# Will this change to a Trainium2 kernel pass its check?

The kernel runs 3 model parts in a row (siglip, confl, internlm) on the 8 cores of one Trainium2 chip. It is written with Tile and Bass and kept as a source tree under src/, which a build step joins into one file. The check builds it, runs it in the instruction-level simulator with the race detector on, and compares the outputs with a reference. The source before the change passes.

## The change

~~~diff
--- a/src/common/outputs.py
+++ b/src/common/outputs.py
@@ -4,10 +4,9 @@
         out = full[256 * h : 256 * h + 256, w * g : w * g + w].rearrange("(u r i) w -> r u i w", u=2, r=8)
         part = src[32 * g : 32 * g + 32, :].rearrange_multi_partition("(u i) w -> u i w", u=2)
         nc.gpsimd.remote_dma_broadcast_einops(out, part, remote_sem=sem, local_sem=s.sent, repeat="R u i w -> S R u i w")
-def send_blocks(nc, s, full, src, sem):
-    out = full.rearrange("(r i) (q w) -> r i q w", r=8, q=8)
+def send_blocks(nc, s, every, src, sem):
     part = src.rearrange_multi_partition("(q i) w -> q i w", q=8)
-    nc.gpsimd.remote_dma_broadcast_einops(out, part, remote_sem=sem, local_sem=s.sent, repeat="R q i w -> S R i q w")
+    nc.gpsimd.remote_dma_broadcast_einops(every, part, remote_sem=sem, local_sem=s.sent, repeat="R q i w -> S (R i) q w")
 def store(eng, out, full):
     view = lambda t: t.rearrange("(p r) c -> p (r c)", p=128)
     eng.dma_start(out=view(out), in_=view(full))
--- a/src/common/plan.py
+++ b/src/common/plan.py
@@ -23,6 +23,7 @@
                 ("recv0", [128, 2, 1152], BF), ("recv1", [128, 2, 1152], BF), ("hid0", [128, 5, 256], BF), ("hid1", [128, 5, 256], BF))
     yield chain(22528, 50176, ("h1", [128, 9, 512], BF), ("xnat", [128, 4, 1152], BF), ("xn1_0", [128, 1152], BF), ("xn1_1", [128, 1152], BF),
                 ("st1", [128, 4, 3, 6], F), ("mv1", [128, 4, 2], F), ("nx1", [128, 2, 2], F), ("nw1", [128, 2, 2, 2], F), ("x64", [64, 1152], BF))
+    yield chain(50176, 55296, ("y2all", [128, 8, 256], BF))
     yield chain(55296, 67776, ("qT", [128, 2, 512], BF), ("kT", [128, 2, 512], BF), ("V", [128, 4, 144], BF), ("P", [128, 3, 512], BF),
                 ("PT", [128, 2, 512], BF), ("mixT", [128, 2, 512], BF), ("sm", [128, 4, 4], F))
     yield chain(67776, 86272, ("cs", [128, 2, 4, 32], BF), ("cexp", [128, 8, 128], BF), ("cosT", [128, 512], BF), ("sinT", [128, 512], BF), ("swap", [128, 128], BF),
@@ -42,6 +43,6 @@
     yield chain(128480, 144864, ("iw_qkv", [128, 16, 512], BF))
     yield chain(175584, SLAB, ("kTc", [128, 128, 128], BF), ("ics", [128, 2, 64], BF))
     yield chain(55296, 67776, ("rowS", [1, 5632], BF))
-    yield chain(191968, 208352, ("rowT", [1, 1920], BF))
+    yield chain(191968, 208352, ("rowT", [1, 1920], BF), ("sg_qkv", [128, 3, 9, 144], BF))
     yield chain(86272, 94464, ("normS", [128, 2, 288], BF), ("normL", [128, 8, 256], BF))
 
--- a/src/schedule.py
+++ b/src/schedule.py
@@ -16,8 +16,8 @@
 ACT = mybir.ActivationFunctionType
 BF = mybir.dt.bfloat16
 TAIL = "junk hI it1 it2 rot vN snew qb qI sT im isum iP iPb idiag iPT hall1 ident ident32 ics iw_qkv kTc xown recv0 sel selg brow st mv tot nw tmp0 normO gsum y1_0 y1_1"
-LAST = "vN idiag iPT v0 v1 v2 v3 mixI iw_o part0 recv0 perm y1_1 sel y2"
-LATER = "y2 mixI y1_0 hI it1 it2 rot vN snew qb qI sT im isum iP iPb idiag iPT".split()
+LAST = "vN idiag iPT v0 v1 v2 v3 mixI iw_o part0 recv0 perm y1_1 sel y2 y2all"
+LATER = "y2 y2all mixI y1_0 hI it1 it2 rot vN snew qb qI sT im isum iP iPb idiag iPT".split()
 def prologue(nc, a, s, stream, ins, vs, vc, vt):
     splan.vectors(vs, ins)
     vectors.load(nc.scalar, vs, a["rowS"], s.vec_in)
@@ -163,7 +163,7 @@
         a.place(table)
     s, stream = Sems(tc), Stream(tc)
     vs, vc, vt = vectors.Vectors(), vectors.Columns(), vectors.Vectors()
-    full = [nc.dram_tensor(f"full{i}", list(o.shape), BF) for i, o in enumerate(outs)]
+    full = [nc.dram_tensor(f"full{i}", list(o.shape), BF) for i, o in enumerate(outs[0:2])]
     with tc.tile_critical(name="blocks", done={(s.fin, 1): a.listed(None, range(8), LATER) + [full[0][:, :]]}):
         prologue(nc, a, s, stream, ins, vs, vc, vt)
         later_loads(nc, a, s, stream, ins)
@@ -178,13 +178,13 @@
             nc.sync.wait_ge(sem, n)
         nc.sync.nop().then_inc(s.fin1, 1)
     outputs.store(nc.sync, outs[1], full[1])
-    with tc.tile_critical(name="last", done={(s.fin2, 1): a.listed(LAST, (0, 1, 2, 3, 5, 6)) + [full[2][:, :]]}):
+    with tc.tile_critical(name="last", done={(s.fin2, 1): a.listed(LAST, (0, 1, 2, 3, 5, 6))}):
         mix.values(nc, a, s, stream)
         mix.project(nc, a, s, stream)
         mix.collect(nc, a, s, 7)
-        outputs.send_blocks(nc, s, full[2], a["y2"][:, :], s.last)
+        outputs.send_blocks(nc, s, a["y2all"][:, :, :], a["y2"][:, :], s.last)
         nc.gpsimd.wait_ge(s.sent, 16 * (1 + 24 + 12 + 16 + 1 + 1))
         nc.gpsimd.wait_ge(s.last, 16)
         nc.gpsimd.nop().then_inc(s.fin2, 1)
-    outputs.store(nc.sync, outs[2], full[2])
+    nc.sync.dma_start(out=outs[2][:, :], in_=a["y2all"][:, :, :].rearrange("p q w -> p (q w)"))
 
--- a/src/siglip/layer.py
+++ b/src/siglip/layer.py
@@ -4,23 +4,23 @@
 from src.siglip.config import D, DH, EPS, FF, K, W
 ACT = mybir.ActivationFunctionType
 def start(nc, a, s, stream, rows, finish):
-    qkv.fold(nc, a, s, stream)
     for pair in range(2):
         for j in range(2):
             entry.statistics(nc, a, 2 * pair + j, stream.at(plan.X0 + 2 * pair + j))
         entry.normalize(nc, a, s, pair)
         if pair == 0:
-            qkv.scale(nc, a, s, 0)
+            qkv.scale(nc, a, s, stream, 0)
         for j in range(2):
             entry.turn(nc, a, s, 2 * pair + j)
             entry.keep(nc, a, s, 2 * pair + j)
         if pair == 0:
-            qkv.scale_k(nc, a, s)
+            qkv.scale_k(nc, a, s, stream)
             finish()
-            qkv.biases(nc, a, s, rows)
         else:
-            qkv.scale(nc, a, s, 2)
+            qkv.scale(nc, a, s, stream, 2)
         qkv.keys(nc, a, s, pair)
+    qkv.fold(nc, a, s)
+    qkv.biases(nc, a, s, rows)
     qkv.keep(nc, a, s)
     qkv.values(nc, a, s)
     entry.residual(nc, a, s)
--- a/src/siglip/qkv.py
+++ b/src/siglip/qkv.py
@@ -4,36 +4,33 @@
 ALU = mybir.AluOpType
 ACT = mybir.ActivationFunctionType
 BANKS = (4, 7, 5, 6)
-def fold(nc, a, s, stream):
-    t, w, ps, bias = nc.tensor, a["sw_qkv"], a.f32(4, 6), a["biasA"]
+def fold(nc, a, s):
+    t, w, ps, bias = nc.tensor, a["sw_qkv"], a.f32(0, 6), a["biasA"]
     t.wait_ge(s.col_act, 1)
     for i in range(3):
-        t.wait_ge(*stream.at(plan.WQ + i))
         for hd in range(HEADS):
             out = ps[0:DH, 2 * i + hd : 2 * i + hd + 1]
             for c in range(K):
                 x = t.matmul(out, w[:, i, c, hd * DH : hd * DH + DH], bias[:, c : c + 1], start=c == 0, stop=c == K - 1, skip_group_check=True)
-        x.then_inc(s.fold_pe, 1)
-def scale(nc, a, s, i):
-    w = a["sw_qkv"][:, i, :, :]
+    x.then_inc(s.fold_pe, 1)
+def scale(nc, a, s, stream, i):
     nc.vector.wait_ge(s.col_act, 1)
-    nc.vector.wait_ge(s.fold_pe, i + 1)
-    nc.vector.tensor_tensor(w, w, a["gainA"][:, :].unsqueeze(2).broadcast_to([128, K, QKV]), ALU.mult).then_inc(s.fold_w, 1)
-def scale_k(nc, a, s):
-    nc.scalar.wait_ge(s.fold_pe, 2)
+    nc.vector.wait_ge(*stream.at(plan.WQ + i))
+    gain = a["gainA"][:, :].unsqueeze(2).broadcast_to([128, K, QKV])
+    nc.vector.tensor_tensor(a["sg_qkv"][:, i, :, :], a["sw_qkv"][:, i, :, :], gain, ALU.mult).then_inc(s.fold_w, 1)
+def scale_k(nc, a, s, stream):
+    nc.scalar.wait_ge(s.col_act, 1)
+    nc.scalar.wait_ge(*stream.at(plan.WK))
     for c in range(K):
-        w = a["sw_qkv"][:, 1, c, :]
-        x = nc.scalar.activation(w, w, ACT.Copy, scale=a["gainA"][:, c : c + 1])
+        x = nc.scalar.activation(a["sg_qkv"][:, 1, c, :], a["sw_qkv"][:, 1, c, :], ACT.Copy, scale=a["gainA"][:, c : c + 1])
     x.then_inc(s.fold_k, 1)
 def biases(nc, a, s, rows):
-    nc.vector.wait_ge(s.fold_pe, 3)
-    nc.vector.tensor_tensor(a["qkvb"][0:DH, :], a.f32(4, 6)[0:DH, :], rows[0:DH, 0:6], ALU.add).then_inc(s.fold_dve, 1)
+    nc.vector.wait_ge(s.fold_pe, 1)
+    nc.vector.tensor_tensor(a["qkvb"][0:DH, :], a.f32(0, 6)[0:DH, :], rows[0:DH, 0:6], ALU.add).then_inc(s.fold_dve, 1)
 def keys(nc, a, s, h):
-    t, h1, w = nc.tensor, a["h1"], a["sw_qkv"]
+    t, h1, w = nc.tensor, a["h1"], a["sg_qkv"]
     t.wait_ge(s.n1_act, 2 * h + 2)
     t.wait_ge(s.n1_evd, 2 * h + 2)
-    if not h:
-        t.wait_ge(s.fold_dve, 1)
     for g in range(4):
         i, hd = g // 2, g % 2
         t.wait_ge(*((s.fold_w, 1), (s.fold_k, 1))[i])
@@ -46,14 +43,16 @@
         i, hd = g // 2, g % 2
         ps, b = a.f32(BANKS[g])[0:DH, :], a["qkvb"][0:DH, g : g + 1]
         if i:
+            nc.scalar.wait_ge(s.fold_dve, 1)
             nc.scalar.wait_ge(s.qk_pe, 5 + g)
             nc.scalar.activation(a["kT"][0:DH, hd, :], ps, ACT.Identity, bias=b).then_inc(s.qk_act, 1)
         else:
             nc.vector.wait_ge(s.qk_pe, 5 + g)
             nc.vector.tensor_scalar(a["qT"][0:DH, hd, :], ps, b, SCALE, ALU.add, ALU.mult).then_inc(s.qk_dve, 1)
 def values(nc, a, s):
-    t, h1, w = nc.tensor, a["h1"], a["sw_qkv"]
+    t, h1, w = nc.tensor, a["h1"], a["sg_qkv"]
     t.wait_ge(s.fold_w, 2)
+    t.wait_ge(s.fold_dve, 1)
     for u in range(4):
         ps = a.f32(u, QKV)
         for c in range(K):
~~~

## Review

The change moves qkv folding after the keys and adds sg_qkv and y2all to the placement plan. How does src/common/plan.py place its chains, and which tiles overlap the two new ones?

~~~text
$ cat -n src/common/plan.py | sed -n '1,60p'
1	from concourse import mybir
2	BF, F = mybir.dt.bfloat16, mybir.dt.float32
3	SLAB = 208896
4	def chain(o, end, *items):
5	    out = {}
6	    for name, shape, dtype in items:
7	        n = 4 if dtype == F else 2
8	        for s in shape[1:]:
9	            n *= s
10	        out[name] = (o, shape, dtype)
11	        o += -(-n // 32) * 32
12	    assert o <= end, (items[0][0], o, end)
13	    return out
14	def tables():
15	    yield chain(0, 2176, ("ident", [128, 128], BF), ("sel", [128, 2, 32], BF), ("gsum", [128, 128], F), ("selg", [4, 128], BF), ("perm", [128, 128], BF),
16	                ("fold", [128, 32], F), ("ident32", [128, 128], F), ("junk", [128, 8], F))
17	    yield chain(2176, 11072, ("biasA", [128, 9], BF), ("gainA", [128, 9], F), ("colC", [128, 96], BF), ("vecS", [128, 64], F), ("vecC", [128, 96], F), ("taps", [128, 15], F),
18	                ("brow", [4, 8, 288], BF), ("qkvb", [128, 6], F))
19	    yield chain(11072, 22528, ("xown", [128, 2, 288], F), ("xn0", [128, 288], BF), ("xn1", [128, 288], BF), ("tmp0", [128, 288], F), ("tmp1", [128, 288], F),
20	                ("normO", [128, 2, 256], BF), ("hsend0", [128, 288], BF), ("hsend1", [128, 288], BF), ("st", [128, 2, 6], F),
21	                ("mv", [128, 2, 2], F), ("tot", [128, 2, 4], F), ("nw", [128, 2, 2, 4], F), ("y0_0", [128, 288], BF), ("y0_1", [128, 288], BF), ("y1_0", [128, 256], BF), ("y1_1", [128, 256], BF), ("y2", [128, 256], BF))
22	    yield chain(22528, 55296, ("hall0", [128, 8, 288], BF), ("hall1", [128, 8, 288], BF), ("part0", [128, 2, 1152], BF), ("part1", [128, 2, 1152], BF),
23	                ("recv0", [128, 2, 1152], BF), ("recv1", [128, 2, 1152], BF), ("hid0", [128, 5, 256], BF), ("hid1", [128, 5, 256], BF))
24	    yield chain(22528, 50176, ("h1", [128, 9, 512], BF), ("xnat", [128, 4, 1152], BF), ("xn1_0", [128, 1152], BF), ("xn1_1", [128, 1152], BF),
25	                ("st1", [128, 4, 3, 6], F), ("mv1", [128, 4, 2], F), ("nx1", [128, 2, 2], F), ("nw1", [128, 2, 2, 2], F), ("x64", [64, 1152], BF))
26	    yield chain(55296, 67776, ("qT", [128, 2, 512], BF), ("kT", [128, 2, 512], BF), ("V", [128, 4, 144], BF), ("P", [128, 3, 512], BF),
27	                ("PT", [128, 2, 512], BF), ("mixT", [128, 2, 512], BF), ("sm", [128, 4, 4], F))
28	    yield chain(67776, 86272, ("cs", [128, 2, 4, 32], BF), ("cexp", [128, 8, 128], BF), ("cosT", [128, 512], BF), ("sinT", [128, 512], BF), ("swap", [128, 128], BF),
29	                ("diag", [128, 15, 128], BF), ("uT", [128, 526], BF), ("qraw", [128, 512], BF), ("kraw", [128, 512], BF), ("vraw", [128, 2, 256], BF), ("rt", [128, 2, 256], F),
30	                ("sig", [128, 2, 256], F), ("cst", [128, 4, 6], F), ("cmv", [128, 4, 2], F), ("csq", [128, 2, 4], F), ("ctot", [128, 2, 4], F), ("cstall", [128, 8, 8], F), ("cn", [128, 4, 128], BF))
31	    yield chain(67776, 86272, ("hI", [128, 8, 128], BF), ("it1", [128, 384], F), ("it2", [128, 384], F), ("rot", [128, 384], F), ("vN", [128, 128], BF),
32	                ("snew", [128, 2], F), ("qb", [128, 256], BF), ("qI", [128, 128, 2], BF), ("sT", [128, 256], F), ("im", [128, 4], F), ("isum", [128, 8], F),
33	                ("iP", [128, 2, 128], F), ("iPb", [128, 2, 128], BF), ("idiag", [128, 2, 128], BF), ("iPT", [128, 128, 2], BF), ("mixI", [128, 256], BF))
34	    yield chain(77536, 86272, ("rowL", [4, 10, 256], BF))
35	    yield chain(94880, 128480, ("sw_qkv", [128, 3, 9, 144], BF), ("sw_o", [72, 2, 1152], BF), ("sw_up", [128, 9, 538], BF), ("sw_down", [128, 5, 1152], BF))
36	    yield chain(94464, 102656, ("v0", [128, 32, 128], BF))
37	    yield chain(144864, 153056, ("v1", [128, 32, 128], BF))
38	    yield chain(102656, 110848, ("iw_o", [128, 2, 2048], BF))
39	    yield chain(112096, 128480, ("v2", [128, 32, 128], BF), ("v3", [128, 32, 128], BF))
40	    yield chain(128480, 175584, ("cw_f1up", [128, 8, 512], BF), ("cw_f1down", [128, 4, 1024], BF), ("cw_qkv", [128, 3, 8, 128], BF), ("cw_o", [128, 1, 1024], BF),
41	                ("cw_pw1", [128, 2, 8, 128], BF), ("cw_pw2", [128, 1, 1024], BF), ("cw_f2up", [128, 8, 512], BF), ("cw_f2down", [128, 4, 1024], BF))
42	    yield chain(128480, 144864, ("iw_qkv", [128, 16, 512], BF))
43	    yield chain(175584, SLAB, ("kTc", [128, 128, 128], BF), ("ics", [128, 2, 64], BF))
44	    yield chain(55296, 67776, ("rowS", [1, 5632], BF))
45	    yield chain(191968, 208352, ("rowT", [1, 1920], BF))
46	    yield chain(86272, 94464, ("normS", [128, 2, 288], BF), ("normL", [128, 8, 256], BF))
~~~

The chains carry fixed byte offsets. kTc (line 43) spans 175584+128*128*2 = 208352; the changed line 45 puts sg_qkv at 191968+1920*2 = 195808 to 195808+3*9*144*2 = 203584, inside kTc. Which order do loads and phases have in src/schedule.py?

~~~text
$ cat -n src/schedule.py | sed -n '1,80p'
1	from concourse import mybir
2	from src.common import consts, outputs, own, plan, vectors
3	from src.common.arena import Arena
4	from src.common.sems import Sems
5	from src.common.stream import Stream
6	from src.common.warm import table, warm
7	from src.confl import attn, chain, conv, ff, tables
8	from src.confl import plan as cplan
9	from src.confl import qkv as cqkv
10	from src.internlm import keys, mix, scores, spread
11	from src.internlm import plan as iplan
12	from src.internlm import qkv as iqkv
13	from src.siglip import entry
14	from src.siglip import layer as siglip
15	from src.siglip import plan as splan
16	ACT = mybir.ActivationFunctionType
17	BF = mybir.dt.bfloat16
18	TAIL = "junk hI it1 it2 rot vN snew qb qI sT im isum iP iPb idiag iPT hall1 ident ident32 ics iw_qkv kTc xown recv0 sel selg brow st mv tot nw tmp0 normO gsum y1_0 y1_1"
19	LAST = "vN idiag iPT v0 v1 v2 v3 mixI iw_o part0 recv0 perm y1_1 sel y2"
20	LATER = "y2 mixI y1_0 hI it1 it2 rot vN snew qb qI sT im isum iP iPb idiag iPT".split()
21	def prologue(nc, a, s, stream, ins, vs, vc, vt):
22	    splan.vectors(vs, ins)
23	    vectors.load(nc.scalar, vs, a["rowS"], s.vec_in)
24	    splan.load(nc, a, stream, ins)
25	    consts.make(nc, a, s)
26	    splan.load_rest(nc, a, stream, ins)
27	    pid = nc.sync.partition_id()
28	    cplan.load(nc, a, stream, ins, pid)
29	    cplan.vectors(vc, vt, ins, pid)
30	    iplan.vectors(vc, ins)
31	    vectors.load(nc.sync, vt, a["rowT"], s.vec_in3)
32	    vectors.load_columns(nc.sync, vc, a["colC"], s.vec_in2)
33	    iplan.keys(nc, a, stream, ins, 0)
34	    nc.tensor.wait_ge(s.con_dve, 1)
35	    ps, loaded = a.f32(7, vs.w), (s.vec_in, 16 * len(vs.loads))
36	    vectors.columns(nc, a, vs, a["rowS"], ps, loaded, s.vec_pe, slice(0, 18))
37	    nc.scalar.wait_ge(s.vec_pe, 1)
38	    nc.scalar.copy(a["biasA"][:, :], ps[:, 0:9])
39	    nc.scalar.copy(a["gainA"][:, :], ps[:, 9:18]).then_inc(s.col_act, 1)
40	    entry.residual_load(nc, a, s, ins, nc.gpsimd.partition_id())
41	    nc.tensor.wait_ge(s.col_act, 1)
42	    vectors.columns(nc, a, vs, a["rowS"], ps, loaded, s.vec_pe, slice(18, None))
43	def later_loads(nc, a, s, stream, ins):
44	    nc.sync.wait_ge(s.gat[1], 48)
45	    nc.sync.wait_ge(s.vec_pe, 3)
46	    iplan.keys(nc, a, stream, ins, 1)
47	    iplan.weights(nc, a, stream, ins)
48	    iplan.last(nc, a, stream, ins)
49	    nc.sync.wait_ge(s.dn_pe, 40)
50	    nc.sync.wait_ge(s.gat[1], 64)
51	    iplan.values(nc, a, stream, ins)
52	def blocks(nc, a, s, stream, vs, vc, vt, full):
53	    S, C = (lambda n: a["vecS"][:, vs.col[n] :]), (lambda n: a["vecC"][:, vc.col[n] :])
54	    C1 = lambda n: C(n)[:, 0:1]
55	    key = lambda c: keys.chunk(nc, a, s, stream, c, (4, 7))
56	    got = lambda h, k, row, factor: chain.collect(nc, a, s, h, k, cplan.ROW[row][1], factor, stream.at(cplan.ROW[row][0]))
57	    take = lambda h: chain.handover(nc, a, s, h, 1, 288, stream.at(splan.BD))
58	    go = lambda h, k, n: chain.settle(nc, a, s, h, k, n)
59	    out = lambda h, k: own.launch(nc, a, s, h, k, 256)
60	    def finish():
61	        vectors.keep(nc, a.f32(7, vs.w), a["vecS"][:, 0 : vs.w], (s.vec_pe, 2), s.vec_dve)
62	        for eng in (nc.scalar, nc.vector, nc.tensor):
63	            eng.wait_ge(s.vec_dve, 1)
64	    siglip.start(nc, a, s, stream, S("b_q"), finish)
65	    siglip.mixes(nc, a, s, stream)
66	    table(nc, a, ACT.Gelu_apprx_tanh, 0)
67	    sgo = lambda h: siglip.settle(nc, a, s, h)
68	    up_bias = a["vecS"][:, vs.col["b_up"] : vs.col["b_up"] + 4], S("b_up_t")
69	    siglip.up(nc, a, s, stream, 0, up_bias, {1: lambda: siglip.collect(nc, a, s, stream, 1), 2: lambda: sgo(1), 4: lambda: own.launch(nc, a, s, 1, 0, 288)})
70	    nc.tensor.wait_ge(s.at_x, 4)
71	    vectors.columns(nc, a, vt, a["rowT"], a.f32(4, 15), (s.vec_in3, 16), s.vec_pe)
72	    vectors.keep(nc, a.f32(4, 15), a["taps"][:, :], (s.vec_pe, 3), s.vec_dve)
73	    vectors.keep(nc, a["colC"][:, 0 : vc.w], a["vecC"][:, 0 : vc.w], (s.vec_in2, 16 * len(vc.loads)), s.vec_dve)
74	    for eng in (nc.scalar, nc.vector):
75	        eng.wait_ge(s.vec_dve, 3)
76	    tables.expand(nc, a, s, stream, a["taps"])
77	    siglip.down(nc, a, s, stream, 0, {})
78	    nc.tensor.wait_ge(s.vec_dve, 3)
79	    tables.norms(nc, a, s, stream)
80	    nc.vector.wait_ge(s.tab_act, 7)
~~~

The kTc loads called in src/schedule.py come in two parts: iplan.keys with argument 0 at line 33 of the prologue, and iplan.keys with 1 at line 46 behind waits on s.gat[1] at 48 and s.vec_pe at 3. Which slices of kTc does each write, on which queue?

~~~text
$ cat -n src/internlm/plan.py | sed -n '1,60p'
1	KEYS = 42
2	W = KEYS + 8
3	WO, ICOS, ISIN = range(W + 6, W + 9)
4	VALS = W + 9
5	KB, VB = 16, 32
6	def vectors(vec, ins):
7	    for t in range(2):
8	        vec.add(f"ilm_g{t}", ins["internlm_g_a"][1024 * t : 1024 * t + 1024], 8)
9	def keys(nc, a, stream, ins, part):
10	    src = ins["internlm_k_past"].rearrange("b k s e -> s (b k) e")
11	    for c in range(4 * part, 4 * part + 4):
12	        stream.load(nc.sync, KEYS + c, a["kTc"][:, KB * c : KB * c + KB, :], src[:, KB * c : KB * c + KB, :])
13	def values(nc, a, stream, ins):
14	    src = ins["internlm_v_past"].rearrange("b k s e -> s (b k) e")
15	    for c in range(4):
16	        stream.load(nc.sync, VALS + c, a[f"v{c}"][:, :, :], src[:, VB * c : VB * c + VB, :])
17	def weights(nc, a, stream, ins):
18	    lo, i = 0, W
19	    for n in ("w_q", "w_k", "w_v"):
20	        w = ins[f"internlm_{n}"]
21	        for t in range(2):
22	            out = a["iw_qkv"][:, 8 * t : 8 * t + 8, lo : lo + w.shape[1]]
23	            stream.load(nc.sync, i, out, w[1024 * t : 1024 * t + 1024, :].rearrange("(p c) n -> p c n", c=8))
24	            i += 1
25	        lo += w.shape[1]
26	def last(nc, a, stream, ins):
27	    stream.load(nc.sync, WO, a["iw_o"][:, :, :], ins["internlm_w_o"].rearrange("(g p) n -> p g n", p=128))
28	    for i, n in ((ICOS, "cos"), (ISIN, "sin")):
29	        stream.load(nc.sync, i, a["ics"][:, i - ICOS, :], ins[f"internlm_{n}"].broadcast_to([128, 64]))
~~~

The change rewrites src/siglip/qkv.py, whose unchanged remainder is not shown in full by the diff. What are the keys, keep and values functions before the change, and which semaphores and banks do they use?

~~~text
$ cat -n src/siglip/qkv.py | sed -n '1,75p'
1	from concourse import mybir
2	from src.siglip import plan
3	from src.siglip.config import DH, HEADS, K, QKV, SCALE
4	ALU = mybir.AluOpType
5	ACT = mybir.ActivationFunctionType
6	BANKS = (4, 7, 5, 6)
7	def fold(nc, a, s, stream):
8	    t, w, ps, bias = nc.tensor, a["sw_qkv"], a.f32(4, 6), a["biasA"]
9	    t.wait_ge(s.col_act, 1)
10	    for i in range(3):
11	        t.wait_ge(*stream.at(plan.WQ + i))
12	        for hd in range(HEADS):
13	            out = ps[0:DH, 2 * i + hd : 2 * i + hd + 1]
14	            for c in range(K):
15	                x = t.matmul(out, w[:, i, c, hd * DH : hd * DH + DH], bias[:, c : c + 1], start=c == 0, stop=c == K - 1, skip_group_check=True)
16	        x.then_inc(s.fold_pe, 1)
17	def scale(nc, a, s, i):
18	    w = a["sw_qkv"][:, i, :, :]
19	    nc.vector.wait_ge(s.col_act, 1)
20	    nc.vector.wait_ge(s.fold_pe, i + 1)
21	    nc.vector.tensor_tensor(w, w, a["gainA"][:, :].unsqueeze(2).broadcast_to([128, K, QKV]), ALU.mult).then_inc(s.fold_w, 1)
22	def scale_k(nc, a, s):
23	    nc.scalar.wait_ge(s.fold_pe, 2)
24	    for c in range(K):
25	        w = a["sw_qkv"][:, 1, c, :]
26	        x = nc.scalar.activation(w, w, ACT.Copy, scale=a["gainA"][:, c : c + 1])
27	    x.then_inc(s.fold_k, 1)
28	def biases(nc, a, s, rows):
29	    nc.vector.wait_ge(s.fold_pe, 3)
30	    nc.vector.tensor_tensor(a["qkvb"][0:DH, :], a.f32(4, 6)[0:DH, :], rows[0:DH, 0:6], ALU.add).then_inc(s.fold_dve, 1)
31	def keys(nc, a, s, h):
32	    t, h1, w = nc.tensor, a["h1"], a["sw_qkv"]
33	    t.wait_ge(s.n1_act, 2 * h + 2)
34	    t.wait_ge(s.n1_evd, 2 * h + 2)
35	    if not h:
36	        t.wait_ge(s.fold_dve, 1)
37	    for g in range(4):
38	        i, hd = g // 2, g % 2
39	        t.wait_ge(*((s.fold_w, 1), (s.fold_k, 1))[i])
40	        ps = a.f32(BANKS[g])[0:DH, h * 256 : h * 256 + 256]
41	        for c in range(K):
42	            x = t.matmul(ps, w[:, i, c, hd * DH : hd * DH + DH], h1[:, c, h * 256 : h * 256 + 256], start=c == 0, stop=c == K - 1, skip_group_check=True)
43	        x.then_inc(s.qk_pe, 1)
44	def keep(nc, a, s):
45	    for g in range(4):
46	        i, hd = g // 2, g % 2
47	        ps, b = a.f32(BANKS[g])[0:DH, :], a["qkvb"][0:DH, g : g + 1]
48	        if i:
49	            nc.scalar.wait_ge(s.qk_pe, 5 + g)
50	            nc.scalar.activation(a["kT"][0:DH, hd, :], ps, ACT.Identity, bias=b).then_inc(s.qk_act, 1)
51	        else:
52	            nc.vector.wait_ge(s.qk_pe, 5 + g)
53	            nc.vector.tensor_scalar(a["qT"][0:DH, hd, :], ps, b, SCALE, ALU.add, ALU.mult).then_inc(s.qk_dve, 1)
54	def values(nc, a, s):
55	    t, h1, w = nc.tensor, a["h1"], a["sw_qkv"]
56	    t.wait_ge(s.fold_w, 2)
57	    for u in range(4):
58	        ps = a.f32(u, QKV)
59	        for c in range(K):
60	            x = t.matmul(ps, h1[:, c, u * 128 : u * 128 + 128], w[:, 2, c, :], start=c == 0, stop=c == K - 1)
61	        x.then_inc(s.v_pe, 1)
62	        eng, sem = ((nc.scalar, s.v_act), (nc.vector, s.v_dve))[u % 2]
63	        eng.wait_ge(s.v_pe, u + 1)
64	        (eng.tensor_copy if u % 2 else eng.copy)(a["V"][:, u, 0:QKV], ps).then_inc(sem, 1)
~~~

The start function in src/siglip/layer.py changes the order of fold, scale, finish and biases. What do its remaining functions do after start?

~~~text
$ cat -n src/siglip/layer.py | sed -n '1,75p'
1	from concourse import mybir
2	from src.common import attention, exchange, mlp, own, vectors
3	from src.siglip import entry, plan, qkv
4	from src.siglip.config import D, DH, EPS, FF, K, W
5	ACT = mybir.ActivationFunctionType
6	def start(nc, a, s, stream, rows, finish):
7	    qkv.fold(nc, a, s, stream)
8	    for pair in range(2):
9	        for j in range(2):
10	            entry.statistics(nc, a, 2 * pair + j, stream.at(plan.X0 + 2 * pair + j))
11	        entry.normalize(nc, a, s, pair)
12	        if pair == 0:
13	            qkv.scale(nc, a, s, 0)
14	        for j in range(2):
15	            entry.turn(nc, a, s, 2 * pair + j)
16	            entry.keep(nc, a, s, 2 * pair + j)
17	        if pair == 0:
18	            qkv.scale_k(nc, a, s)
19	            finish()
20	            qkv.biases(nc, a, s, rows)
21	        else:
22	            qkv.scale(nc, a, s, 2)
23	        qkv.keys(nc, a, s, pair)
24	    qkv.keep(nc, a, s)
25	    qkv.values(nc, a, s)
26	    entry.residual(nc, a, s)
27	def mixes(nc, a, s, stream):
28	    q = lambda hd, t: a["qT"][0:DH, hd, t * 128 : t * 128 + 128]
29	    k = lambda hd: a["kT"][0:DH, hd, :]
30	    v = lambda c, hd: a["V"][:, c, hd * DH : hd * DH + DH]
31	    mix = lambda hd, h: a["mixT"][0:DH, hd, h * 256 : h * 256 + 256]
32	    bias = lambda hd: a["qkvb"][0:DH, 4 + hd : 5 + hd]
33	    for sem in (s.qk_dve, s.qk_act, s.v_act, s.v_dve):
34	        nc.tensor.wait_ge(sem, 2)
35	    nc.gpsimd.wait_ge(s.v_pe, 4)
36	    exchange.credit(nc, s, s.free, *(a[n][:] for n in ("recv0", "recv1", "hall0", "hall1")))
37	    nc.gpsimd.wait_ge(s.free, exchange.ARRIVE)
38	    nc.vector.wait_ge(s.res_act, 2)
39	    nc.tensor.wait_ge(s.res_act, 2)
40	    vectors.spread(nc, a, (4, 7), a["brow"][:, 2:4, :], a["normS"], (stream.at(plan.GM), stream.at(plan.BM)), (s.tab_pe, 0), (s.tab_act, 0))
41	    nc.tensor.wait_ge(s.tab_act, 2)
42	    nc.vector.wait_ge(s.tab_act, 2)
43	    piece = lambda q: lambda: project(nc, a, s, stream, 0, {}, range(2 * q, 2 * q + 2))
44	    hooks = {5: piece(0), 6: piece(1), 7: piece(2), 8: lambda: collect(nc, a, s, stream, 0)}
45	    attention.run(nc, a, s, 0, q, k, v, mix, bias, DH, 0, hooks)
46	    project(nc, a, s, stream, 1, {0: lambda: settle(nc, a, s, 0), "last": lambda: own.launch(nc, a, s, 0, 0, W)})
47	def project(nc, a, s, stream, h, hooks, only=range(6)):
48	    lhs = lambda m, u: a["mixT"][0:DH, m, h * 256 + u * 128 : h * 256 + u * 128 + 128]
49	    ready = [(s.at_x, 2 * h + 1), (s.at_x, 2 * h + 2)]
50	    mlp.down(nc, a, s, h, (6 * h, 3 * h, 3 * h), D, lhs, [DH, DH], a["sw_o"], ready, stream.at(plan.WO), True, hooks, only)
51	def settle(nc, a, s, h):
52	    own.average(nc, a, s, h, 0)
53	    own.normalize(nc, a, s, h, 0, W, EPS, a["normS"][:, 0, :], a["normS"][:, 1, :])
54	def up(nc, a, s, stream, h, bias, hooks):
55	    cols = a["sw_up"][:, :, 0:512].rearrange("p c (q m) -> p c m q", m=4)
56	    w = lambda c, m: cols[:, c, m, :] if m < 4 else a["sw_up"][:, c, 512:538]
57	    mlp.up(nc, a, s, h, 5 * h, K, w, FF, ACT.Gelu_apprx_tanh, lambda m: bias[0][:, m : m + 1] if m < 4 else bias[1][:, 0:1], 1, stream.at(plan.UP), hooks)
58	def down(nc, a, s, stream, h, hooks):
59	    lhs = lambda m, u: a[f"hid{h}"][0 : FF[m], m, u * 128 : u * 128 + 128]
60	    ready = [(s.up_act, 5 * h + m + 1) for m in range(5)]
61	    nc.tensor.wait_ge(*stream.at(plan.DOWN_T))
62	    mlp.down(nc, a, s, h, (12 + 6 * h, 6 + 6 * h, 6), D, lhs, FF, a["sw_down"], ready, stream.at(plan.DOWN), False, hooks)
63	def collect(nc, a, s, stream, h):
64	    own.total(nc, a, s, h, 0, W, a["brow"][:, 0, 0:W], stream.at(plan.BO))
65	    own.update(nc, a, s, h, 0, W)
~~~

The statistics and turn steps belong to src/siglip/entry.py, whose PSUM banks matter because the changed fold writes bank 0 after them. Which banks and semaphores do normalize, turn, keep and residual use?

~~~text
$ cat -n src/siglip/entry.py | sed -n '1,75p'
1	from concourse import bass, mybir
2	from src.common.rsqrt import rsqrt
3	from src.siglip import plan
4	from src.siglip.config import EPS, K, W
5	ALU = mybir.AluOpType
6	CUT = 5
7	def statistics(nc, a, t, loaded):
8	    v, x, st = nc.vector, a["xnat"][:, t, :], a["st1"][:, t, :, :]
9	    v.wait_ge(*loaded)
10	    for i in range(3):
11	        v.bn_stats(st[:, i, :], x[:, i * 384 : i * 384 + 384])
12	    v.drain()
13	    v.bn_aggr(a["mv1"][:, t, :], st)
14	def normalize(nc, a, s, pair):
15	    v, mv, nx = nc.vector, a["mv1"], a["nx1"][:, pair, :]
16	    v.drain()
17	    v.tensor_scalar(nx, mv[:, 2 * pair : 2 * pair + 2, 1], -1.0, -EPS, ALU.mult, ALU.add)
18	    r = rsqrt(v, nx, a["nw1"][:, pair, :, :])
19	    v.drain()
20	    for j in range(2):
21	        t = 2 * pair + j
22	        if pair:
23	            v.wait_ge(s.n1_pe, 2 * j + 2)
24	        v.tensor_scalar(a[f"xn1_{j}"][:, :], a["xnat"][:, t, :], mv[:, t, 0:1], r[:, j : j + 1], ALU.subtract, ALU.mult).then_inc(s.n1_dve, 1)
25	def turn(nc, a, s, t):
26	    p, xn = nc.tensor, a[f"xn1_{t % 2}"][:, :].rearrange("r (p c) -> r c p", c=K)
27	    p.wait_ge(s.n1_dve, t + 1)
28	    for first, last, b, sem in ((0, CUT, 0, s.n1_act), (CUT, K, 2, s.n1_evd)):
29	        if t > 1:
30	            p.wait_ge(sem, t - 1)
31	        for c in range(first, last):
32	            o = (c - first) * 128
33	            i = p.transpose(a.b16(b + t % 2)[:, o : o + 128], xn[:, c, :], a["ident"][:, :])
34	        i.then_inc(s.n1_pe, 1)
35	def keep(nc, a, s, t):
36	    out = a["h1"][:, :, t * 128 : t * 128 + 128]
37	    view = lambda b, n: a.b16(b + t % 2)[:, 0 : n * 128].rearrange("p (c t) -> p c t", c=n)
38	    nc.scalar.wait_ge(s.n1_pe, 2 * t + 1)
39	    nc.scalar.copy(out[:, 0:CUT, :], view(0, CUT)).then_inc(s.n1_act, 1)
40	    nc.vector.wait_ge(s.n1_pe, 2 * t + 2)
41	    nc.vector.tensor_copy(out[:, CUT:K, :], view(2, K - CUT)).then_inc(s.n1_evd, 1)
42	def residual_load(nc, a, s, ins, pid):
43	    for t in range(4):
44	        nc.gpsimd.dma_start(out=a["x64"][16 * t : 16 * t + 16, :], in_=ins["siglip_x"][bass.ds(pid * 16 + 128 * t, 16), :]).then_inc(s.res_in, 16)
45	def residual(nc, a, s):
46	    nc.tensor.wait_ge(s.res_in, 64)
47	    nc.tensor.wait_ge(s.qk_act, 2)
48	    for h in range(2):
49	        ps, r = a.f32(5 + h, W), slice(32 * h, 32 * h + 32)
50	        for g in range(4):
51	            i = nc.tensor.matmul(ps[32 * g : 32 * g + 32, :], a["ident"][r, r], a["x64"][r, W * g : W * g + W], start=True, stop=True, skip_group_check=True)
52	        i.then_inc(s.res_pe, 1)
53	        nc.scalar.wait_ge(s.res_pe, h + 1)
54	        nc.scalar.copy(a["xown"][:, h, 0:W], ps).then_inc(s.res_act, 1)
~~~

Hazards now named: PE fold reads sw_qkv slot 2 with no stream wait; DVE keep reads qkvb after DVE biases without drain; kTc load over sg_qkv; bank 0 reuse. In which order does src/siglip/plan.py load WQ, WK, WV and X0 onward?

~~~text
$ cat -n src/siglip/plan.py | sed -n '1,60p'
1	from src.siglip.config import DH
2	X0, X1, X2, X3, WQ, WK, WV, WO, UP, DOWN, DOWN_T, BO, BD, GM, BM = range(15)
3	def vectors(vec, ins):
4	    g = lambda n: ins[f"siglip_{n}"]
5	    for n in ("b_a", "g_a"):
6	        vec.add(n, g(n), 9)
7	    for n in ("b_q", "b_k", "b_v"):
8	        vec.add(n, g(n), 1, 2)
9	    vec.add("b_up", g("b_up")[0:512], 4)
10	    vec.add("b_up_t", g("b_up")[512:538])
11	def rows(w, k):
12	    return w.rearrange("(p c) n -> p c n", c=k)
13	def load(nc, a, stream, ins):
14	    g = lambda n: ins[f"siglip_{n}"]
15	    x = g("x").rearrange("(t p) n -> p t n", p=128)
16	    for t in range(4):
17	        stream.load(nc.sync, X0 + t, a["xnat"][:, t, :], x[:, t, :])
18	    for i, n in enumerate(("w_q", "w_k", "w_v")):
19	        stream.load(nc.sync, WQ + i, a["sw_qkv"][:, i, :, :], rows(g(n), 9))
20	def load_rest(nc, a, stream, ins):
21	    g = lambda n: ins[f"siglip_{n}"]
22	    put = lambda i, out, in_: stream.load(nc.sync, i, out, in_)
23	    put(WO, a["sw_o"][:, :, :], g("w_o").rearrange("(h p) n -> p h n", p=DH))
24	    put(UP, a["sw_up"][:, :, :], rows(g("w_up"), 9))
25	    put(DOWN, a["sw_down"][:, 0:4, :], rows(g("w_down")[0:512, :], 4))
26	    put(DOWN_T, a["sw_down"][0:26, 4, :], g("w_down")[512:538, :])
27	    for i, n in ((BO, "b_o"), (BD, "b_down"), (GM, "g_m"), (BM, "b_m")):
28	        put(i, a["brow"][:, i - BO, :], g(n).rearrange("(g w) -> g w", g=4))
~~~

The load order of the siglip weights is known; what matters equally is the semaphore scheme. How does src/common/stream.py assign semaphores to loads?

~~~text
$ cat -n src/common/stream.py | sed -n '1,50p'
1	RING = 16
2	class Stream:
3	    def __init__(self, tc):
4	        self.ring = [tc.alloc_semaphore(f"load{i}") for i in range(RING)]
5	    def at(self, i):
6	        return self.ring[i % RING], 16 * (i // RING + 1)
7	    def load(self, eng, i, out, in_):
8	        if i >= RING:
9	            eng.wait_ge(self.ring[i % RING], 16 * (i // RING))
10	        eng.dma_start(out=out, in_=in_).then_inc(self.ring[i % RING], 16)
~~~

The changed order puts the vector write of qkvb right before the vector read in qkv.keep. Which lines in docs say what vector instructions in one queue see of each other, and when drain is needed?

~~~text
$ grep -rnE 'drain|[Ss]ame engine|same-engine|in.order|pipelin' docs
(library or docs, not printed)
~~~

WV has index 6 and so uses ring semaphore load6; qkvb is written at qkv.py line 30 by the vector engine and read at lines 50 (scalar) and 53 (vector), and the changed order puts no drain between the vector write and the vector read. The grep pointed to engines/02-vector-engine.md lines 313 to 349. What rule does that page give for a same-engine read after write?

~~~text
$ cat -n docs/trainium-docs/engines/02-vector-engine.md | sed -n '309,375p'
(library or docs, not printed)
~~~

The page warns that, with no semaphore between two consecutive vector instructions (measured there in the default relaxed ordering mode), the vector engine's own pipeline flush does not make the second one's read of what the first wrote safe, and its model of held instructions compares start quadrants. The vector helpers may add further waits for the tensor engine ahead of the fold. What do columns and keep in src/common/vectors.py wait on and increment?

~~~text
$ cat -n src/common/vectors.py | sed -n '1,75p'
1	class Vectors:
2	    def __init__(self):
3	        self.n, self.w, self.col, self.loads, self.cuts = 0, 0, {}, [], []
4	    def add(self, name, ap, k=1, blocks=1):
5	        n = ap.shape[0]
6	        self.col[name] = self.w
7	        self.loads.append((self.n, n, ap))
8	        for b in range(blocks):
9	            m = n // blocks
10	            for c in range(k):
11	                self.cuts.append((self.w, self.n + b * m + c, m // k, k))
12	                self.w += 1
13	        self.n += n
14	class Columns:
15	    def __init__(self):
16	        self.w, self.col, self.loads = 0, {}, []
17	    def add(self, name, ap, k=1):
18	        self.col[name] = self.w
19	        self.loads.append((self.w, k, ap))
20	        self.w += k
21	def load_columns(eng, vec, tile, sem):
22	    for lo, k, ap in vec.loads:
23	        eng.dma_start(out=tile[:, lo : lo + k], in_=ap.rearrange("(p k) -> p k", k=k)).then_inc(sem, 16)
24	def load(eng, vec, row, sem):
25	    for lo, n, ap in vec.loads:
26	        eng.dma_start(out=row[:, lo : lo + n], in_=ap.rearrange("(r n) -> r n", r=1)).then_inc(sem, 16)
27	def columns(nc, a, vec, row, ps, loaded, sem, part=slice(None)):
28	    t, one = nc.tensor, a["ident"][0:1, 0:1]
29	    if not part.start:
30	        t.matmul(ps, a["ident"][:, :], a["sel"][:, 0, 16:17].broadcast_to([128, vec.w]), start=True, stop=True, skip_group_check=True)
31	    t.wait_ge(*loaded)
32	    for w, lo, n, k in vec.cuts[part]:
33	        x = t.matmul(ps[0:n, w : w + 1], row[:, lo : lo + (n - 1) * k + 1 : k], one, start=True, stop=True, skip_group_check=True)
34	    x.then_inc(sem, 1)
35	def keep(nc, ps, out, ready, sem):
36	    nc.vector.wait_ge(*ready)
37	    nc.vector.tensor_copy(out, ps).then_inc(sem, 1)
38	def spread(nc, a, banks, rows, out, loaded, pe, act):
39	    t, n, W = nc.tensor, rows.shape[1], rows.shape[2]
40	    per = 512 // W
41	    for load in loaded:
42	        t.wait_ge(*load)
43	    for j in range(0, n, per):
44	        ps, k = a.f32(banks[j // per]), min(per, n - j)
45	        if j // per > 1:
46	            t.wait_ge(act[0], act[1] + j // per - 1)
47	        for i in range(k):
48	            x = t.matmul(ps[:, i * W : i * W + W], a["selg"][:, :], rows[:, j + i, :], start=True, stop=True, skip_group_check=True)
49	        x.then_inc(pe[0], 1)
50	        nc.scalar.wait_ge(pe[0], pe[1] + j // per + 1)
51	        nc.scalar.copy(out[:, j : j + k, :], ps[:, 0 : k * W].rearrange("p (i w) -> p i w", i=k)).then_inc(act[0], 1)
~~~

The slot 2 read in fold is still open. Which lines in src name WQ, WK or WV or wait on the load ring?

~~~text
$ grep -rnE 'WQ|WK|WV|stream\.at\(|\.ring' src
src/schedule.py:56:    got = lambda h, k, row, factor: chain.collect(nc, a, s, h, k, cplan.ROW[row][1], factor, stream.at(cplan.ROW[row][0]))
src/schedule.py:57:    take = lambda h: chain.handover(nc, a, s, h, 1, 288, stream.at(splan.BD))
src/schedule.py:147:    got = lambda: chain.collect(nc, a, s, 0, 5, cplan.ROW["b_f2down"][1], 0.5, stream.at(cplan.B_F2))
src/schedule.py:171:        for sem, n in ((s.gat[1], 96), (s.y_dve, 3), (s.yout0, 16 * 8), (s.il_dve, 1), (s.dn_act, 42), (s.dn_dve, 14), (s.up_act, 26), *(stream.at(iplan.ISIN + c) for c in range(5))):
src/internlm/mix.py:13:            t.wait_ge(*stream.at(plan.VALS + part))
src/internlm/mix.py:20:    t.wait_ge(*stream.at(plan.WO))
src/internlm/qkv.py:11:        v.wait_ge(*stream.at(plan.W + 2 * i + t))
src/internlm/qkv.py:34:    v.wait_ge(*stream.at(plan.ICOS))
src/internlm/qkv.py:35:    v.wait_ge(*stream.at(plan.ISIN))
src/internlm/keys.py:5:    t.wait_ge(*stream.at(plan.KEYS + c))
src/common/stream.py:4:        self.ring = [tc.alloc_semaphore(f"load{i}") for i in range(RING)]
src/common/stream.py:6:        return self.ring[i % RING], 16 * (i // RING + 1)
src/common/stream.py:9:            eng.wait_ge(self.ring[i % RING], 16 * (i // RING))
src/common/stream.py:10:        eng.dma_start(out=out, in_=in_).then_inc(self.ring[i % RING], 16)
src/confl/ff.py:7:    mlp.up(nc, a, s, h, n, K, lambda c, m: cols[:, c, m, :], FF, ACT.Silu, lambda m: bias[:, m : m + 1], arrived, stream.at(load), hooks)
src/confl/ff.py:11:    mlp.down(nc, a, s, h, pieces, D, lhs, FF, a[f"cw_{f}down"], ready, stream.at(load), False, hooks)
src/confl/tables.py:9:        v.wait_ge(*stream.at(plan.COS + i))
src/confl/tables.py:34:    loaded = [stream.at(plan.NORMS + i) for i in range(10)]
src/confl/attn.py:18:    mlp.down(nc, a, s, h, pieces, D, lhs, [128], a["cw_o"], [(s.at_x, outs + 2 * h + 2)], stream.at(plan.WO), True, hooks, only)
src/confl/plan.py:2:(F1UP, F1DOWN, WQ, WK, WV, WO, COS, SIN, B_F1, B_O, PW1U, PW1G, PW2, B_PW2, F2UP, F2DOWN, B_F2, NORMS) = range(15, 33)
src/confl/plan.py:23:        put(WQ + i, a["cw_qkv"][:, i, :, :], rows(g(f"w_{n}"), 8))
src/confl/conv.py:16:        t.wait_ge(*stream.at(plan.PW1U + i))
src/confl/conv.py:65:    mlp.down(nc, a, s, h, pieces, D, lhs, [128], a["cw_pw2"], [(s.cv_act, h + 1)], stream.at(plan.PW2), True, hooks)
src/confl/qkv.py:14:        t.wait_ge(*stream.at(plan.WQ + i))
src/siglip/layer.py:10:            entry.statistics(nc, a, 2 * pair + j, stream.at(plan.X0 + 2 * pair + j))
src/siglip/layer.py:40:    vectors.spread(nc, a, (4, 7), a["brow"][:, 2:4, :], a["normS"], (stream.at(plan.GM), stream.at(plan.BM)), (s.tab_pe, 0), (s.tab_act, 0))
src/siglip/layer.py:50:    mlp.down(nc, a, s, h, (6 * h, 3 * h, 3 * h), D, lhs, [DH, DH], a["sw_o"], ready, stream.at(plan.WO), True, hooks, only)
src/siglip/layer.py:57:    mlp.up(nc, a, s, h, 5 * h, K, w, FF, ACT.Gelu_apprx_tanh, lambda m: bias[0][:, m : m + 1] if m < 4 else bias[1][:, 0:1], 1, stream.at(plan.UP), hooks)
src/siglip/layer.py:61:    nc.tensor.wait_ge(*stream.at(plan.DOWN_T))
src/siglip/layer.py:62:    mlp.down(nc, a, s, h, (12 + 6 * h, 6 + 6 * h, 6), D, lhs, FF, a["sw_down"], ready, stream.at(plan.DOWN), False, hooks)
src/siglip/layer.py:64:    own.total(nc, a, s, h, 0, W, a["brow"][:, 0, 0:W], stream.at(plan.BO))
src/siglip/plan.py:2:X0, X1, X2, X3, WQ, WK, WV, WO, UP, DOWN, DOWN_T, BO, BD, GM, BM = range(15)
src/siglip/plan.py:19:        stream.load(nc.sync, WQ + i, a["sw_qkv"][:, i, :, :], rows(g(n), 9))
src/siglip/qkv.py:11:        t.wait_ge(*stream.at(plan.WQ + i))
~~~

Grep lists the stream.at calls and the uses of the ring; in the changed source the vector scale of slot 2 waits for siglip WV and signals fold_w 2, and besides it the sync queue waits for load6 before it issues load 22 (stream.py 9). Two hazards stand open, slot 2 of sw_qkv and qkvb; the remote pattern rules were not shown. Does the check report a race?

## Verdict

1. The change moves fold behind both keys stages, writes scaled weights to sg_qkv, and receives y2 in y2all.
2. Slot 2 fires. Old fold waited on the tensor engine for WQ+i (qkv.py 11). New fold has only col_act; keys has waited fold_w 1 (Q), fold_k 1 (K) and n1_evd 4, raised by keep before scale(2) on the vector queue. WV (plan.py 19) is loaded after X3, WQ and WK. Its wait now sits in scale(2), signalled by fold_w 2, which the tensor engine awaits in values, after fold. Load write and matmul read are unordered.
3. qkvb fires. Old biases fed fold_dve, then keys, then qk_pe 5. Now the vector keep waits qk_pe 5 and 6, both raised before fold, without drain or fold_dve; start partitions are equal, so nothing holds it. The scalar keep and values do wait fold_dve.
4. Bank 0: keys(1) awaits n1_act 4, so evacuation is finished; values awaits fold_dve. Closed.
5. sg_qkv, 195808 to 203584, lies in kTc's second half, loaded after vec_pe 3 (schedule.py 45, 71), behind values. Closed; rowT ends at 195808.
6. The grouped repeat pattern was not confirmed: open, weighed low.
7. No wait cycle was found: fold needs nothing behind biases. Outcome: data race.

Forecast: data race.

## The check

~~~text
tile_stack_siglip_confl_internlm.py: 37 modules, 1340 lines
E   concourse.bass_interp.WorkerRaceCondition: Worker process crashed during simulation: 1 (exit code 1), 2 (exit code 1), 3 (exit code 1), 4 (exit code 1), 5 (exit code 1), 6 (exit code 1), 7 (exit code 1), 8 (exit code 1)
E   Worker 1 raised bass_rust.RaceCondition: Single-core race (core 0)
E   READ(timed_kernel/sw_qkv_187) without proper synchronization with prior op WRITE(timed_kernel/sw_qkv_187) that updates load6 to 16, but this READ only waited on load6 >= 0. The prior op is SDMA packets on HWDGE queue of SP (qSPDynamicHW) engines 0,1,2,3,4,5,6,7,8,9,10,11,12,13,14,15 (#6 on engine 0).
E   Prior Instruction I-227 :  SP DMACopy out=[dt.bfloat16@timed_kernel/sw_qkv_187_set+2592:[[3888, 128], [1, 1296]]] in=[dt.bfloat16@siglip_w_v_set:[[1296, 128], [1, 1296]]] queue=qSPDynamicHW mode=Copy oob_is_err=True cce_op=AluOpType.bypass single_packet=False ant_dge_precooked=True  update:S[load6]+=16 layer=timed_kernel
E   Current Instruction I-680 :  PE Matmult out=[dt.float32@bank0_set+4:[[512, 72], [1, 1]]] in=[dt.bfloat16@timed_kernel/biasA_102_set:[[9, 128], [1, 1]], dt.bfloat16@timed_kernel/sw_qkv_187_set+2592:[[3888, 128], [1, 72]]] start_tensor_calc=True stop_tensor_calc=False tile_size=(128, 128) tile_position=(0, 0)  layer=timed_kernel
E   Prior WRITE AP: PhysicalAccessPattern(ap=[[3888, 128], [1, 1296]], offset=2592, dtype=dt.bfloat16, dynamic_ap_info=None, memref='timed_kernel/sw_qkv_187', memsetref='timed_kernel/sw_qkv_187_set', shape_register=None, bass_ap=None)
E   Current READ AP: PhysicalAccessPattern(ap=[[3888, 128], [1, 72]], offset=2592, dtype=dt.bfloat16, dynamic_ap_info=None, memref='timed_kernel/sw_qkv_187', memsetref='timed_kernel/sw_qkv_187_set', shape_register=None, bass_ap=None)
E   Shadow view of prior WRITE:19
E   Shadow view of current READ:354
E   Prior Instruction Traceback:
E     File "test_sim_stack_siglip_confl_internlm.py", line 1161, in test_tile_stack_siglip_confl_internlm
E       _rtest()
E     File "test_sim_stack_siglip_confl_internlm.py", line 867, in test_tile_stack_siglip_confl_internlm
E       _ret = tile_stack_siglip_confl_internlm_kernel(tc, ins, outs)
E     File "src/main.py:6, in tile_stack_siglip_confl_internlm_kernel
E       schedule__run(tc, ins, outs)
E     File "src/schedule.py:168, in schedule__run
E       schedule__prologue(nc, a, s, stream, ins, vs, vc, vt)
E     File "src/schedule.py:24, in schedule__prologue
E       siglip_plan__load(nc, a, stream, ins)
E     File "src/siglip/plan.py:19, in siglip_plan__load
E       stream.load(nc.sync, siglip_plan__WQ + i, a["sw_qkv"][:, i, :, :], siglip_plan__rows(g(n), 9))
E     File "src/common/stream.py:10, in load
E       eng.dma_start(out=out, in_=in_).then_inc(self.ring[i % common_stream__RING], 16)
E   Current Instruction Traceback:
E     File "test_sim_stack_siglip_confl_internlm.py", line 1161, in test_tile_stack_siglip_confl_internlm
E       _rtest()
E     File "test_sim_stack_siglip_confl_internlm.py", line 867, in test_tile_stack_siglip_confl_internlm
E       _ret = tile_stack_siglip_confl_internlm_kernel(tc, ins, outs)
E     File "src/main.py:6, in tile_stack_siglip_confl_internlm_kernel
E       schedule__run(tc, ins, outs)
E     File "src/schedule.py:170, in schedule__run
E       schedule__blocks(nc, a, s, stream, vs, vc, vt, full)
E     File "src/schedule.py:64, in schedule__blocks
E       siglip_layer__start(nc, a, s, stream, S("b_q"), finish)
E     File "src/siglip/layer.py:22, in siglip_layer__start
E       siglip_qkv__fold(nc, a, s)
E     File "src/siglip/qkv.py:14, in siglip_qkv__fold
E       x = t.matmul(out, w[:, i, c, hd * siglip_config__DH : hd * siglip_config__DH + siglip_config__DH], bias[:, c : c + 1], start=c == 0, stop=c == siglip_config__K - 1, skip_group_check=True)
E   caused by RuntimeError: in instruction I-680: OpDebugInfo(OpDebugInfoData { op_name: None, tensorizer_id: None, filename: Some("tile_stack_siglip_confl_internlm.py"), lineno: Some(1014), bass_funcname: Some("siglip_qkv__fold"), kernel_name: Some("test_tile_stack_siglip_confl_internlm:timed_kernel"), 
E   (The other workers' errors are in this exception's `raised`, and on stderr.)
1 failed
~~~

## Finding the cause

The output confirms the slot 2 race: the fold's matmul read sw_qkv from element offset 2592 on and had only waited for load6 >= 0. The unordered qkvb pair, found in qkv.py before the verdict, is cured in the same patch. Does the check now pass with both waits added?

The message names the tensor engine's matmul at qkv.py line 14 reading sw_qkv slot 2 against the WV load of siglip/plan.py line 19, which raises load6 to 16. The change removed stream.at(WQ + i) from fold and gave it to the scales. keys waits for fold_w 1 and fold_k 1, which cover WQ and WK, but the WV scale signals fold_w 2, which the tensor engine awaited after fold, in values. A wait for fold_w 2 ahead of fold orders the read behind load6. A second gap of the same reordering, not yet reported, is qkvb: biases now follows both keys stages, so qk_pe 5 and 6 no longer imply fold_dve 1 for the vector keep, which therefore waits for it itself.

~~~diff
--- a/src/siglip/qkv.py
+++ b/src/siglip/qkv.py
@@ -7,6 +7,7 @@
 def fold(nc, a, s):
     t, w, ps, bias = nc.tensor, a["sw_qkv"], a.f32(0, 6), a["biasA"]
     t.wait_ge(s.col_act, 1)
+    t.wait_ge(s.fold_w, 2)
     for i in range(3):
         for hd in range(HEADS):
             out = ps[0:DH, 2 * i + hd : 2 * i + hd + 1]
@@ -47,6 +48,7 @@
             nc.scalar.wait_ge(s.qk_pe, 5 + g)
             nc.scalar.activation(a["kT"][0:DH, hd, :], ps, ACT.Identity, bias=b).then_inc(s.qk_act, 1)
         else:
+            nc.vector.wait_ge(s.fold_dve, 1)
             nc.vector.wait_ge(s.qk_pe, 5 + g)
             nc.vector.tensor_scalar(a["qT"][0:DH, hd, :], ps, b, SCALE, ALU.add, ALU.mult).then_inc(s.qk_dve, 1)
 def values(nc, a, s):
~~~

The check likely passes: fold_w 2 comes from the vector engine after load6 and before biases, so no cycle arises, and fold_dve 1 orders qkvb. The remaining doubt is the remote send into y2all, whose grouped pattern has built but whose peer ordering has not yet run.

~~~text
tile_stack_siglip_confl_internlm.py: 37 modules, 1342 lines
Relative error of output 0 in the simulator: 3.627e-03
Relative error of output 1 in the simulator: 4.877e-03
Relative error of output 2 in the simulator: 6.304e-03
1 passed
~~~

The fix was run again with one part left out at a time (lines of the changed kernel):
- src/siglip/qkv.py:10: needed; without it: E   concourse.bass_interp.WorkerRaceCondition: Worker process crashed during simulation: 1 (exit code 1), 2 (exit code 1), 3 (exit code 1), 4 (exit code 1), 5 (exit code 1), 6 (exit code 1), 7 (exit c
- src/siglip/qkv.py:50: needed; without it: E   concourse.bass_interp.WorkerRaceCondition: Worker process crashed during simulation: 1 (exit code 1), 2 (exit code 1), 3 (exit code 1), 4 (exit code 1), 5 (exit code 1), 6 (exit code 1), 7 (exit c

## Why

In src/siglip/qkv.py the change removed the ring waits from fold and gave them to scale and scale_k. The wait for WV, on load6, then reached the tensor engine through fold_w 2, which it awaited in values, after fold. The RaceCondition names that pair: the load of sw_qkv slot 2 and fold's matmul. Moving biases behind both keys stages also left the vector read of qkvb in keep behind qk_pe 5 and 6, raised before fold. With the added waits for fold_w 2 in fold and fold_dve 1 in keep the check passed; with either one left out it ended in WorkerRaceCondition, but the cut text of those runs names no tile.

In the versions that passed, fold read each sw_qkv slot behind its load's semaphore or a count raised after a wait on it; in the first check, slot 2 had neither.

Read before the verdict: src/common/plan.py:1-60, src/schedule.py:1-80, src/internlm/plan.py:1-60, src/siglip/qkv.py:1-75, src/siglip/layer.py:1-75, src/siglip/entry.py:1-75, src/siglip/plan.py:1-60, src/common/stream.py:1-50, docs/trainium-docs/engines/02-vector-engine.md:309-375, src/common/vectors.py:1-75.
